# Will this change to a Trainium2 kernel pass its check?

The kernel runs 3 model parts in a row (gemma, jetmoe, whisper) on the 8 cores of one Trainium2 chip. It is written with Tile and Bass and kept as a source tree under src/, which a build step joins into one file. The check builds it, runs it in the instruction-level simulator with the race detector on, and compares the outputs with a reference. The source before the change passes.

## The change

~~~diff
--- a/src/gemma/ffn.py
+++ b/src/gemma/ffn.py
@@ -3,13 +3,14 @@
 from src.common.order import mm
 from src.common.rows import moving
 from src.gemma.config import D, FT, KT, TOK
-CHUNKS = [(n, min(512, D - n)) for n in range(0, D, 512)]
-def to_rows(k, innerT, weight, i, send):
-    for n, w in CHUNKS:
-        ps = k.acc([128, 512])
-        k.matmuls(ps[:, 0:w], ((innerT[:, f, i * 128 : (i + 1) * 128], wf[:, n : n + w]) for f, wf in enumerate(weight)))
-        k.evac(send[:, n : n + w], ps[:, 0:w])
-        yield mm(len(weight), w)
+CHUNK = 384
+HALF = D // 2
+def to_rows(k, innerT, weight, i, send, columns):
+    for n in range(columns.start, columns.stop, CHUNK):
+        ps = k.acc([128, CHUNK])
+        blocks = [weight(f, n) for f in range(innerT.shape[1])]
+        yield from k.steps(ps[:], ((innerT[:, f, i * 128 : (i + 1) * 128], w) for f, w in enumerate(blocks)), CHUNK, 9)
+        k.evac(send[:, n - columns.start : n - columns.start + CHUNK], ps[:])
 def load_hidden(k):
     blocks = []
     for b in range(3):
@@ -20,12 +21,9 @@
         blocks.append(pair)
     return blocks
 def load_down(k):
-    down = []
-    for f in range(0, FT, 3):
-        src = k.ins["gemma_w_down"].rearrange("(f p) d -> p f d", p=128)[:, f : f + 3, :]
-        t = k.stream.load("g_down", [128, 3, D], BF16, src)
-        down += [t[:, j, :] for j in range(3)]
-    return down
+    src = k.ins["gemma_w_down"].rearrange("(f p) d -> p f d", p=128)
+    blocks = [k.stream.load("g_down", [128, FT, CHUNK], BF16, src[:, :, n : n + CHUNK]) for n in range(0, D, CHUNK)]
+    return lambda f, n: blocks[n // CHUNK][:, f, :]
 def hidden(k, hT, blocks, fs, tiles, hid):
     nc, n = k.nc, 128 * len(tiles)
     at = slice(tiles.start * 128, tiles.stop * 128)
--- a/src/gemma/layer.py
+++ b/src/gemma/layer.py
@@ -2,6 +2,7 @@
 from src.common.order import Event
 from src.gemma import attention, ffn, front, qkv, stages
 from src.gemma.config import BLOCKS, D, FT, KT, TT
+from src.gemma.ffn import HALF
 SCATTERED, GATHERED = 9000, 9000
 class Gemma:
     def __init__(self, k):
@@ -11,7 +12,8 @@
         self.v = k.place("g_v", [128, TT, 256], BF16)
         self.mixT = k.place("g_mixT", [128, 2, 512], BF16)
         self.hid = k.place("g_hid", [128, FT, 512], BF16)
-        self.send = [k.place("send", [128, D], BF16, at=4608 * (i % 2)) for i in range(8)]
+        self.send = [k.place("send", [128, D], BF16, at=4608 * (i % 2)) for i in range(4)]
+        self.send2 = [k.place("send", [128, HALF], BF16, at=2304 * (i % 4)) for i in range(8)]
         self.recv = [k.place("recv", [128, D], BF16, at=4608 * (i % 4)) for i in range(8)]
         self.hT = k.place("g_hT", [128, TT, 8, 288], BF16)
         self.ready = [Event() for _ in range(TT)]
@@ -49,7 +51,7 @@
         def rows_out(i):
             attention.mix(k, p[i], self.v, f.rs, i, self.mixT)
             yield 1000
-            yield from ffn.to_rows(k, self.mixT, [self.wo[:, 0, :], self.wo[:, 1, :]], i, self.send[i])
+            yield from ffn.to_rows(k, self.mixT, lambda f, n: self.wo[:, f, n : n + ffn.CHUNK], i, self.send[i], range(D))
             landed = round1.scatter(self.recv[i][:], self.send[i][:])
             k.line.spawn(self.middle(i, landed, round1), rank=1, delay=SCATTERED)
         yield from tile(0)
@@ -86,8 +88,16 @@
         yield from ffn.hidden(*args, range(3, FT), range(0, 4), self.hid)
     def outer(self, round2, after):
         k = self.k
-        for i in range(TT):
-            yield from ffn.to_rows(k, self.hid, self.down, i, self.send[4 + i])
-            landed = round2.scatter(self.recv[4 + i][:], self.send[4 + i][:])
-            k.line.spawn(after(i, landed, self.recv[4 + i]), rank=1, delay=SCATTERED)
+        first = []
+        for half in range(2):
+            cut = range(half * HALF, (half + 1) * HALF)
+            for i in range(TT):
+                send, recv = self.send2[4 * half + i], self.recv[4 + i]
+                yield from ffn.to_rows(k, self.hid, self.down, i, send, cut)
+                landed = round2.scatter(recv[:, cut.start : cut.stop], send[:])
+                if half:
+                    both = [first[i], landed]
+                    k.line.spawn(after(i, lambda both=both: [w() for w in both], recv), rank=1, delay=SCATTERED)
+                else:
+                    first.append(landed)
 
--- a/src/jetmoe/config.py
+++ b/src/jetmoe/config.py
@@ -7,7 +7,7 @@
 SHARED = 176
 SHARED_TILES = ((0, 128), (128, SHARED - 128))
 CAP = 160
-BLOCK = 256
+BLOCK = 384
 SLOT_TILES = ((0, 128), (128, CAP - 128))
 EPS = 1e-5
 CUTS = [(PARTS, 0, 128), (PARTS - 16, 128, WIDTH)]
--- a/src/jetmoe/experts.py
+++ b/src/jetmoe/experts.py
@@ -3,21 +3,21 @@
 from src.common.order import mm
 from src.jetmoe.config import BLOCK, CAP, D, FT, INNER, KT, SLOT_TILES
 def load(k):
-    blocks, down = [], []
+    gate_up, down = [], []
     for f in range(0, INNER, BLOCK):
-        pair = []
+        w = min(BLOCK, INNER - f)
         for name in ("gate", "up"):
-            src = k.ins[f"jetmoe_w_{name}"][0].rearrange("(k p) f -> p k f", p=128)[:, :, f : f + BLOCK]
-            pair.append(k.stream.load(f"m_{name}", [128, KT, BLOCK], BF16, src))
-        blocks.append(pair)
+            src = k.ins[f"jetmoe_w_{name}"][0].rearrange("(k p) f -> p k f", p=128)[:, :, f : f + w]
+            gate_up.append(k.stream.load(f"m_{name}", [128, KT, w], BF16, src))
     for n in range(0, D, BLOCK):
-        src = k.ins["jetmoe_w_down"][0].rearrange("(f p) d -> p f d", p=128)[:, :, n : n + BLOCK]
-        down.append(k.stream.load("m_down", [128, FT, BLOCK], BF16, src))
-    return blocks, down
+        w = min(BLOCK, D - n)
+        src = k.ins["jetmoe_w_down"][0].rearrange("(f p) d -> p f d", p=128)[:, :, n : n + w]
+        down.append(k.stream.load("m_down", [128, FT, w], BF16, src))
+    return [gate_up[n : n + 2] for n in range(0, len(gate_up), 2)], down
 def hidden(k, hgT, blocks, hid):
     nc = k.nc
     for f in range(FT):
-        b, at = divmod(f, 2)
+        b, at = divmod(f, 3)
         ps = k.acc([128, 2, CAP])
         for n, w in enumerate(blocks[b]):
             k.matmuls(ps[:, n, :], ((w[:, kt, at * 128 : at * 128 + 128], hgT[:, kt, :]) for kt in range(KT)))
@@ -28,7 +28,7 @@
 def shrink(k, hid, down, yT, y):
     nc = k.nc
     for n in range(KT):
-        b, at = divmod(n, 2)
+        b, at = divmod(n, 3)
         ps = k.acc([128, CAP])
         k.matmuls(ps[:], ((down[b][:, f, at * 128 : at * 128 + 128], hid[:, f, :]) for f in range(FT)))
         k.evac(yT[:, n, :], ps[:])
--- a/src/plan.py
+++ b/src/plan.py
@@ -38,7 +38,6 @@
     s["c_mask"] = (s["m_hsT0"][0], 1536)
     s["vec_rows"], s["w_rows"] = (s["send"][0], 256), (s["send"][0] + 256, 256)
     s["m_hT"], s["m_yT"] = (s["m_y"][0], 8192), (s["m_hgT"][0], 5120)
-    s["every_y1"] = (s["send"][0], 9216 + 18432)
     s["g_junk"] = (s["g_rot"][0], 4608)
     s["ring"] = (at, (SBUF_BYTES - at) // 64 * 64)
     return s
--- a/src/schedule.py
+++ b/src/schedule.py
@@ -34,7 +34,7 @@
         moe = JetMoe(k, gemma)
         moe.load()
         whisper.load()
-        every_y0 = k.stream.room("every_y0", [128, 8, 4, WIDTH], BF16, fill=True)
+        every = k.stream.room("every", [128, 8, 4, WIDTH], BF16, fill=True)
         rounds = k.exchange
         def main():
             yield from whisper.memory.turn()
@@ -45,18 +45,16 @@
             slots.make(k)
             moe.slots = slots
             yield from gemma.inner()
-            second = rounds.open([*gemma.recv[4:8], moe.h_all], 8)
+            second = rounds.open([*gemma.recv[4:8], moe.h_all], 12)
             yield from gemma.outer(second, moe.take_over(second))
-            third = lambda: rounds.open([*moe.recv, whisper.h_all[0], every_y0], 6)
-            yield from moe.main(third, lambda: k.line.spawn(collected(k, rounds.current, gemma.rows.y0, every_y0, outs[0]), rank=4))
+            third = lambda: rounds.open([*moe.recv, whisper.h_all[0], every], 6)
+            yield from moe.main(third, lambda: k.line.spawn(collected(k, rounds.current, gemma.rows.y0, every, outs[0]), rank=4))
             yield moe.finished[0]
             yield from whisper.main(rounds.current, last_round, moe.y1[0:64, 0, :])
         def last_round():
             yield moe.finished[3]
-            every_y1 = k.place("every_y1", [128, 8, 4, WIDTH], BF16)
-            k.nc.gpsimd.memset(every_y1[:], 0.0)
-            rounds.open([*whisper.buffers, every_y1], SENDS + 1)
-            yield from collected(k, rounds.current, moe.y1, every_y1, outs[1])
+            rounds.open([*whisper.buffers, every], SENDS + 1)
+            yield from collected(k, rounds.current, moe.y1, every, outs[1])
         k.line.spawn(main(), rank=5)
         with tc.manual_schedule(engines={E.PE, E.Pool}):
             k.line.run()
--- a/src/whisper/vectors.py
+++ b/src/whisper/vectors.py
@@ -11,9 +11,9 @@
     for name, n in COLUMNS:
         src = k.ins[f"whisper_{name}"]
         full = n // 128
-        nc.gpsimd.dma_start(out=rows[at : at + full, :], in_=src[0 : full * 128].rearrange("(k p) -> k p", p=128))
+        nc.scalar.dma_start(out=rows[at : at + full, :], in_=src[0 : full * 128].rearrange("(k p) -> k p", p=128))
         if n % 128:
-            nc.gpsimd.dma_start(out=rows[at + full : at + full + 1, 0 : n % 128], in_=src[full * 128 : n].rearrange("(o d) -> o d", o=1))
+            nc.scalar.dma_start(out=rows[at + full : at + full + 1, 0 : n % 128], in_=src[full * 128 : n].rearrange("(o d) -> o d", o=1))
             full += 1
         where[name] = (at, at + full)
         at += full
~~~

## Review

The diff removes every_y1 from src/plan.py, adds send2 halves in src/gemma/layer.py, raises the second round's count from 8 to 12 and reuses one tile named every for two rounds. This look follows those names: where are every, send, rounds.open, scatter, SENDS and collected defined and used across src?

~~~text
$ grep -rnE 'every|rounds?[0-9]?\.(open|current)|def (scatter|open|collected|gather|place|room|load|steps|acc|evac|matmuls)\b|SENDS|"send"|\.send\b' src
src/jetmoe/experts.py:5:def load(k):
src/jetmoe/layer.py:12:        self.send = [k.place("send", [128, D], BF16, at=4608 * (i % 2)) for i in range(TT)]
src/jetmoe/layer.py:22:    def load(self):
src/jetmoe/layer.py:62:            yield from combine.tile(k, i, self.slots, y, self.hsT, self.sd, self.send[i])
src/jetmoe/layer.py:63:            landed = exchange.scatter(self.recv[i][:], self.send[i][:])
src/jetmoe/shared.py:5:def load(k):
src/whisper/selfattn.py:6:def load(k):
src/whisper/cross.py:6:def load(k):
src/whisper/cross.py:13:def attend(k, hT, wq, cols, kT, v, exchange, every):
src/whisper/cross.py:41:            landed = exchange.gather(every[0:TOK], st[0:TOK].rearrange("p a h -> p (a h)"))
src/whisper/cross.py:50:    scale = shares(k, st, every)
src/whisper/cross.py:62:def shares(k, st, every):
src/whisper/cross.py:67:    nc.vector.tensor_copy(other[0:TOK].rearrange("p a h -> p (a h)"), every[0:TOK, sibling, :].rearrange("p o f -> p (o f)"))
src/whisper/layer.py:6:SCATTERED, GATHERED, SENDS = 5000, 5000, 7
src/whisper/layer.py:14:        self.every = k.place("w_every", [128, 8, 16], F32)
src/whisper/layer.py:15:        self.buffers = [*self.h_all, *self.recv, self.every]
src/whisper/layer.py:16:    def load(self):
src/whisper/layer.py:64:        yield from cross.attend(k, k.hT, self.wcq, c, self.memory.kT, self.memory.v, exchange, self.every)
src/whisper/vectors.py:6:def load(k):
src/whisper/memory.py:11:    def load(self):
src/whisper/ffn.py:4:def load(k):
src/schedule.py:11:from src.whisper.layer import SENDS, Whisper
src/schedule.py:13:def collected(k, exchange, mine, every, out):
src/schedule.py:15:    exchange.to_first(every[0:PARTS], mine[0:PARTS])
src/schedule.py:16:    k.nc.gpsimd.tensor_copy(every[0:PARTS, 0], mine[0:PARTS])
src/schedule.py:21:            k.nc.sync.dma_start(out=rows, in_=every[b * 16 : b * 16 + 16, :, i, 0:w])
src/schedule.py:37:        every_y0 = k.stream.room("every_y0", [128, 8, 4, WIDTH], BF16, fill=True)
src/schedule.py:44:            yield from gemma.attend(rounds.open([*gemma.recv[0:4], gemma.hT], 8))
src/schedule.py:48:            second = rounds.open([*gemma.recv[4:8], moe.h_all], 8)
src/schedule.py:50:            third = lambda: rounds.open([*moe.recv, whisper.h_all[0], every_y0], 6)
src/schedule.py:51:            yield from moe.main(third, lambda: k.line.spawn(collected(k, rounds.current, gemma.rows.y0, every_y0, outs[0]), rank=4))
src/schedule.py:53:            yield from whisper.main(rounds.current, last_round, moe.y1[0:64, 0, :])
src/schedule.py:56:            every_y1 = k.place("every_y1", [128, 8, 4, WIDTH], BF16)
src/schedule.py:57:            k.nc.gpsimd.memset(every_y1[:], 0.0)
src/schedule.py:58:            rounds.open([*whisper.buffers, every_y1], SENDS + 1)
src/schedule.py:59:            yield from collected(k, rounds.current, moe.y1, every_y1, outs[1])
src/gemma/stages.py:14:    def load(self):
src/gemma/layer.py:14:        self.send = [k.place("send", [128, D], BF16, at=4608 * (i % 2)) for i in range(8)]
src/gemma/layer.py:19:    def load(self):
src/gemma/layer.py:52:            yield from ffn.to_rows(k, self.mixT, [self.wo[:, 0, :], self.wo[:, 1, :]], i, self.send[i])
(73 lines in all)
~~~

The grep listed 40 of 73 lines: both collected calls and the opens are in src/schedule.py, while the definitions of scatter and open were not among those shown. This look reads the function collected and the main order: what waits for the DMA reads of every before round four may overwrite it?

~~~text
$ cat -n src/schedule.py | sed -n '1,66p'
1	from contextlib import ExitStack
2	from concourse import mybir
3	from src.common.arena import BF16
4	from src.common.kernel import Kernel
5	from src.common.order import Timeline
6	from src.gemma.config import BLOCKS, PARTS, WIDTH
7	from src.gemma.layer import Gemma
8	from src.jetmoe.gates import Slots
9	from src.jetmoe.layer import JetMoe
10	from src.plan import sbuf_map
11	from src.whisper.layer import SENDS, Whisper
12	E = mybir.EngineType
13	def collected(k, exchange, mine, every, out):
14	    columns = out.shape[1]
15	    exchange.to_first(every[0:PARTS], mine[0:PARTS])
16	    k.nc.gpsimd.tensor_copy(every[0:PARTS, 0], mine[0:PARTS])
17	    for b in range(BLOCKS):
18	        w = min(WIDTH, columns - b * WIDTH)
19	        for i in range(4):
20	            rows = out[i * 128 : (i + 1) * 128, b * WIDTH : b * WIDTH + w].rearrange("(r a) n -> a r n", a=16)
21	            k.nc.sync.dma_start(out=rows, in_=every[b * 16 : b * 16 + 16, :, i, 0:w])
22	    yield 0
23	def run(tc, ins, outs):
24	    with ExitStack() as stack:
25	        k = Kernel(tc, stack, sbuf_map(), ins, outs)
26	        k.line = Timeline()
27	        gemma, whisper = Gemma(k), Whisper(k)
28	        whisper.load_vectors()
29	        gemma.rows.load()
30	        slots = Slots(k)
31	        whisper.memory.load()
32	        gemma.load()
33	        gemma.load_ffn()
34	        moe = JetMoe(k, gemma)
35	        moe.load()
36	        whisper.load()
37	        every_y0 = k.stream.room("every_y0", [128, 8, 4, WIDTH], BF16, fill=True)
38	        rounds = k.exchange
39	        def main():
40	            yield from whisper.memory.turn()
41	            whisper.prepare()
42	            yield from whisper.remember()
43	            gemma.prepare()
44	            yield from gemma.attend(rounds.open([*gemma.recv[0:4], gemma.hT], 8))
45	            slots.make(k)
46	            moe.slots = slots
47	            yield from gemma.inner()
48	            second = rounds.open([*gemma.recv[4:8], moe.h_all], 8)
49	            yield from gemma.outer(second, moe.take_over(second))
50	            third = lambda: rounds.open([*moe.recv, whisper.h_all[0], every_y0], 6)
51	            yield from moe.main(third, lambda: k.line.spawn(collected(k, rounds.current, gemma.rows.y0, every_y0, outs[0]), rank=4))
52	            yield moe.finished[0]
53	            yield from whisper.main(rounds.current, last_round, moe.y1[0:64, 0, :])
54	        def last_round():
55	            yield moe.finished[3]
56	            every_y1 = k.place("every_y1", [128, 8, 4, WIDTH], BF16)
57	            k.nc.gpsimd.memset(every_y1[:], 0.0)
58	            rounds.open([*whisper.buffers, every_y1], SENDS + 1)
59	            yield from collected(k, rounds.current, moe.y1, every_y1, outs[1])
60	        k.line.spawn(main(), rank=5)
61	        with tc.manual_schedule(engines={E.PE, E.Pool}):
62	            k.line.run()
63	            rounds.close()
64	        print(f"PE timeline: {k.line.now / 1e3:.0f} us, waiting {k.line.stalls / 1e3:.0f} us")
~~~

The reads of every in collected are sync DMAs at src/schedule.py:21, and nothing in that file shows a wait on them; rounds is k.exchange (line 38), and the tiles every_y0 and every_y1 are among the outs of rounds.open (lines 50 and 58). This look asks which file defines to_first, and which lines there define the methods open, scatter, gather and close.

~~~text
$ grep -rnE 'def (to_first|open|scatter|gather|close|take_over|steps|room|place|acc|stream)\b|class ' src
src/jetmoe/gates.py:4:class Slots:
src/jetmoe/layer.py:8:class JetMoe:
src/jetmoe/layer.py:28:    def take_over(self, round2):
src/whisper/layer.py:7:class Whisper:
src/whisper/memory.py:5:class Memory:
src/gemma/stages.py:4:class Rows:
src/gemma/layer.py:6:class Gemma:
src/gemma/front.py:6:class Front:
src/gemma/front.py:14:    def room(self):
src/common/arena.py:11:class Arena:
src/common/arena.py:18:    def place(self, name, shape, dtype, at=0):
src/common/stream.py:2:class Stream:
src/common/stream.py:9:    def room(self, name, shape, dtype, fill=False):
src/common/order.py:5:class Event:
src/common/order.py:8:class Timeline:
src/common/consts.py:4:class Consts:
src/common/exchange.py:8:class Round:
src/common/exchange.py:15:    def scatter(self, recv, send):
src/common/exchange.py:17:    def gather(self, every, mine):
src/common/exchange.py:21:    def to_first(self, every, mine):
src/common/exchange.py:33:class Exchange:
src/common/exchange.py:36:    def open(self, outs, sends):
src/common/exchange.py:41:    def close(self):
src/common/kernel.py:10:class Kernel:
src/common/kernel.py:22:    def place(self, name, shape, dtype, at=0):
src/common/kernel.py:24:    def acc(self, shape, dtype=F32, ring=(0, 1, 2, 3)):
src/common/kernel.py:40:    def steps(self, out, pairs, columns, every=6):
src/build.py:43:class Module:
src/build.py:112:            self.edit(n.lineno, line.index(n.name.encode(), line.index(b"class " if isinstance(n, ast.ClassDef) else b"def ", n.col_offset) + 4), n.name, self.prefix + n.name)
src/build.py:181:    def place(name):
~~~

The grep put open, scatter, to_first and close in src/common/exchange.py:8-41. This look reads that file: how does a Round count its sends, what does open touch and wait for in its outs, and can a reader still pending on every block or be overtaken by the next round?

~~~text
$ cat -n src/common/exchange.py | sed -n '1,60p'
1	from concourse import mybir
2	from concourse.replica_groups import get_cc_xor_peer_info
3	Pool = mybir.EngineType.Pool
4	ALL = [list(range(8))]
5	SCATTER = "R (S a) d -> S (R a) d"
6	GATHER = "R p f -> S p R f"
7	GATHER_ROWS = "R (b a) n -> S (R a) (b n)"
8	class Round:
9	    def __init__(self, tc, cc):
10	        self.tc, self.cc, self.free = tc, cc, list(cc.sems)
11	    def _send(self, out, in_, **pattern):
12	        sem = self.free.pop(0)
13	        n = self.cc.remote_dma_broadcast_einops(out, in_, remote_sem=sem, **pattern)
14	        return lambda: self.cc.wait_inc(sem, n, acquire=[out])
15	    def scatter(self, recv, send):
16	        return self._send(recv, send, rearrange=SCATTER, sizes={"S": 8})
17	    def gather(self, every, mine):
18	        return self._send(every, mine, repeat=GATHER)
19	    def gather_rows(self, every, mine, blocks):
20	        return self._send(every, mine, repeat=GATHER_ROWS, sizes={"b": blocks})
21	    def to_first(self, every, mine):
22	        sem = self.free.pop(0)
23	        for arm in self.tc.SwitchCoreId([Pool]):
24	            rank = arm.logical % 8
25	            peers = {r: get_cc_xor_peer_info(arm.logical, rank ^ r, node_id_4=arm.node_id_4) for r in range(8) if r != rank}
26	            if rank:
27	                to = peers[0]
28	                self.cc.remote_dma(
29	                    every[:, rank], mine, remote_sem=sem, pid=to.peer_pid, routing_id=to.peer_routing_id, dma_engine_mask=to.peer_dma_mask)
30	            else:
31	                self.cc.wait_entry_barrier(synchronizes=[every])
32	                self.cc.wait_inc(sem, sum(p.peer_dma_mask.bit_count() for p in peers.values()), acquire=[every])
33	class Exchange:
34	    def __init__(self, tc):
35	        self.tc, self.context = tc, None
36	    def open(self, outs, sends):
37	        self.close()
38	        self.context = self.tc.collective(replica_groups=ALL, shared_outs=[t[:, :] if len(t.shape) == 2 else t[:] for t in outs], sems=sends)
39	        self.current = Round(self.tc, self.context.__enter__())
40	        return self.current
41	    def close(self):
42	        if self.context:
43	            assert not self.current.free, f"{len(self.current.free)} sends of the round are missing"
44	            self.context.__exit__(None, None, None)
45	            self.context = None
~~~

In src/common/exchange.py each send pops one semaphore (line 12), close asserts none is left (line 43), and rank 0 alone runs wait_entry_barrier in to_first (line 31); what orders pending readers is not shown there. The diff's to_rows now calls k.steps with an open k.acc. How does src/common/kernel.py reuse PSUM banks, and where does steps yield?

~~~text
$ cat -n src/common/kernel.py | sed -n '1,70p'
1	import concourse.bass as bass
2	from concourse import mybir
3	from src.common.arena import Arena, F32
4	from src.common.consts import Consts
5	from src.common.exchange import Exchange
6	from src.common.order import mm
7	from src.common.stream import Stream
8	ACT = mybir.ActivationFunctionType
9	ALU = mybir.AluOpType
10	class Kernel:
11	    X = mybir.AxisListType.X
12	    ds = staticmethod(bass.ds)
13	    float32 = F32
14	    def __init__(self, tc, stack, spans, ins, outs):
15	        self.tc, self.nc, self.ins, self.outs = tc, tc.nc, ins, outs
16	        self.arena = Arena(tc, stack, spans)
17	        self.stream = Stream(tc.nc, self.arena, "ring")
18	        self.exchange = Exchange(tc)
19	        self.consts = Consts(tc.nc, self.arena)
20	        self.pool_id = tc.nc.gpsimd.partition_id()
21	        self.flip = 0
22	    def place(self, name, shape, dtype, at=0):
23	        return self.arena.place(name, shape, dtype, at)
24	    def acc(self, shape, dtype=F32, ring=(0, 1, 2, 3)):
25	        return self.arena.bank(ring, shape, dtype)
26	    def fold(self, shape):
27	        return self.arena.bank((4, 5), shape, F32)
28	    def tr(self, shape, dtype=mybir.dt.bfloat16, ring=(6, 7)):
29	        return self.arena.bank(ring, shape, dtype)
30	    def evac(self, out, in_):
31	        self.flip += 1
32	        if self.flip % 2:
33	            self.nc.scalar.copy(out, in_)
34	        else:
35	            self.nc.vector.tensor_copy(out, in_)
36	    def matmuls(self, out, pairs):
37	        pairs = list(pairs)
38	        for n, (lhsT, rhs) in enumerate(pairs):
39	            self.nc.tensor.matmul(out, lhsT, rhs, start=n == 0, stop=n == len(pairs) - 1)
40	    def steps(self, out, pairs, columns, every=6):
41	        pairs = list(pairs)
42	        for n, (lhsT, rhs) in enumerate(pairs):
43	            self.nc.tensor.matmul(out, lhsT, rhs, start=n == 0, stop=n == len(pairs) - 1)
44	            if n % every == every - 1 and n < len(pairs) - 1:
45	                yield mm(every, columns)
46	        yield mm((len(pairs) - 1) % every + 1, columns)
~~~

steps yields after every ninth matmul while more remain (src/common/kernel.py:44), and acc takes a bank of ring 0 to 3 through arena.bank (line 25); how banks recycle was not in those lines. This look shows Arena, placed in src/common/arena.py by the earlier class list: what waits do placing and banking impose?

~~~text
$ grep -rnE '^\s*(def|return|self|for|if|else|elif|while|class|[a-z_, ]+ ?[+]?=|yield|assert|with|import|from|[A-Z0-9_, ]+ =).*' src/common/arena.py
1:import concourse.bass as bass
2:from concourse import mybir
3:F32 = mybir.dt.float32
4:BF16 = mybir.dt.bfloat16
5:I32 = mybir.dt.int32
6:KB = 1024
7:SBUF_BYTES = 206 * KB
8:BANK = 2 * KB
9:def width(dtype):
10:    return 2 if dtype == BF16 else 4
11:class Arena:
12:    def __init__(self, tc, stack, spans):
13:        self.tc, self.spans = tc, spans
14:        self.pool = stack.enter_context(tc.tile_pool(name="arena", bufs=1))
15:        self.banks = stack.enter_context(tc.tile_pool(name="banks", bufs=1, space=bass.MemoryType.PSUM))
16:        self.turn = {}
17:        self.count = 0
18:    def place(self, name, shape, dtype, at=0):
19:        offset, size = self.spans[name]
20:        need = width(dtype)
21:        for n in shape[1:]:
23:        assert at + need <= size, f"{name}: {at} + {need} > {size}"
24:        assert offset + size <= SBUF_BYTES, f"{name} ends at {offset + size}"
25:        return self.raw(name, shape, dtype, offset + at)
26:    def raw(self, name, shape, dtype, offset):
27:        self.count += 1
28:        full = [128, *shape[1:]]
29:        t = self.pool.tile(full, dtype, name=f"{name}_{self.count}", offset=offset)
30:        return t
31:    def bank(self, ring, shape, dtype=F32):
32:        i = self.turn.get(ring, 0)
33:        self.turn[ring] = i + 1
34:        self.count += 1
35:        return self.banks.tile([128, *shape[1:]], dtype, name=f"ps{self.count}", offset=ring[i % len(ring)] * BANK)
~~~

Stream is built on the arena's span named ring (src/common/kernel.py:17). This look reads src/common/stream.py: in what order are the loads placed in the ring, on which queue, and what does room with fill=True write into the tile every?

~~~text
$ cat -n src/common/stream.py | sed -n '1,40p'
1	from src.common.arena import width
2	class Stream:
3	    def __init__(self, nc, arena, span):
4	        self.nc, self.arena = nc, arena
5	        self.base, self.size = arena.spans[span]
6	        self.cursor = 0
7	    def restart(self):
8	        self.cursor = 0
9	    def room(self, name, shape, dtype, fill=False):
10	        t = self._next(name, shape, dtype)
11	        if fill:
12	            self.nc.vector.memset(t[:], 0.0)
13	        else:
14	            self.nc.vector.memset(t[0:1, 0, 0:1], 0.0)
15	        return t
16	    def _next(self, name, shape, dtype):
17	        need = width(dtype)
18	        for n in shape[1:]:
19	            need *= n
20	        need = (need + 63) // 64 * 64
21	        if self.cursor + need > self.size:
22	            self.cursor = 0
23	        t = self.arena.raw(name, shape, dtype, self.base + self.cursor)
24	        self.cursor += need
25	        return t
26	    def load(self, name, shape, dtype, *sources):
27	        t = self._next(name, shape, dtype)
28	        for s in sources:
29	            out, in_ = s if isinstance(s, tuple) else (lambda t: t[: shape[0]], s)
30	            self.nc.sync.dma_start(out=out(t), in_=in_)
31	        return t
~~~

src/common/stream.py shows loads on sync in call order (line 30), placement at a cursor that returns to 0 on overflow (lines 21-22), and a vector memset of all of a filled room (line 12). Arena.bank rotates banks without looking at open accumulations (src/common/arena.py:32-35). The ring layout depends on sizes: which loads, rooms, restarts and constants set it, and who else uses BLOCK or CHUNKS?

~~~text
$ grep -rnE 'stream\.|[^_]restart|CHUNKS|[^A-Z_]BLOCK[^S_]|^(D|KT|FT|TT|INNER|D, |KT, |FT, |[A-Z]+, [A-Z, ]+|F|WIDTH|PARTS|BLOCKS|TOK|SBUF_BYTES|CAP|E|FF|HID|FH) = ' src
src/jetmoe/experts.py:4:from src.jetmoe.config import BLOCK, CAP, D, FT, INNER, KT, SLOT_TILES
src/jetmoe/experts.py:7:    for f in range(0, INNER, BLOCK):
src/jetmoe/experts.py:10:            src = k.ins[f"jetmoe_w_{name}"][0].rearrange("(k p) f -> p k f", p=128)[:, :, f : f + BLOCK]
src/jetmoe/experts.py:11:            pair.append(k.stream.load(f"m_{name}", [128, KT, BLOCK], BF16, src))
src/jetmoe/experts.py:13:    for n in range(0, D, BLOCK):
src/jetmoe/experts.py:14:        src = k.ins["jetmoe_w_down"][0].rearrange("(f p) d -> p f d", p=128)[:, :, n : n + BLOCK]
src/jetmoe/experts.py:15:        down.append(k.stream.load("m_down", [128, FT, BLOCK], BF16, src))
src/jetmoe/config.py:2:D = 2048
src/jetmoe/config.py:3:KT = D // 128
src/jetmoe/config.py:4:TT = 4
src/jetmoe/config.py:5:INNER = 2816
src/jetmoe/config.py:6:FT = INNER // 128
src/jetmoe/config.py:9:CAP = 160
src/jetmoe/layer.py:7:SCATTERED, GATHERED = 9000, 9000
src/jetmoe/layer.py:26:        k.stream.restart()
src/jetmoe/shared.py:8:    return k.stream.load("s_gu", [128, KT, 2, SHARED], BF16, *w)
src/jetmoe/shared.py:10:    return [k.stream.load("s_sd", [n, D], BF16, k.ins["jetmoe_w_sd"][at : at + n, :]) for at, n in SHARED_TILES]
src/whisper/selfattn.py:7:    w = {n: k.stream.load(f"w_{n}", [128, KT, MINE], BF16, k.ins[f"whisper_w_{n}"].rearrange("(k p) f -> p k f", p=128)) for n in "qkv"}
src/whisper/selfattn.py:9:    o = k.stream.load(
src/whisper/cross.py:7:    q = k.stream.load("w_cq", [128, KT, MINE], BF16, k.ins["whisper_w_cq"].rearrange("(k p) f -> p k f", p=128))
src/whisper/cross.py:9:    o = k.stream.load(
src/whisper/config.py:1:D = 1280
src/whisper/config.py:2:KT = D // 128
src/whisper/config.py:3:TOK = 96
src/whisper/config.py:9:FT = HIDDEN // 128
src/whisper/config.py:14:BLOCKS, WIDTH = 4, 384
src/whisper/config.py:15:PARTS = BLOCKS * 16
src/whisper/layer.py:6:SCATTERED, GATHERED, SENDS = 5000, 5000, 7
src/whisper/ffn.py:5:    up = k.stream.load("w_up", [128, KT, HIDDEN], BF16, k.ins["whisper_w_up"].rearrange("(k p) f -> p k f", p=128))
src/whisper/ffn.py:6:    down = k.stream.load("w_down", [128, FT, D], BF16, k.ins["whisper_w_down"].rearrange("(f p) d -> p f d", p=128))
src/schedule.py:12:E = mybir.EngineType
src/schedule.py:37:        every_y0 = k.stream.room("every_y0", [128, 8, 4, WIDTH], BF16, fill=True)
src/gemma/config.py:1:D = 2304
src/gemma/config.py:2:KT = D // 128
src/gemma/config.py:3:TOK = 512
src/gemma/config.py:4:TT = TOK // 128
src/gemma/config.py:7:FT = HIDDEN // 128
src/gemma/config.py:9:BLOCKS, WIDTH = 6, 384
src/gemma/config.py:10:PARTS = BLOCKS * 16
src/gemma/layer.py:5:SCATTERED, GATHERED = 9000, 9000
(49 lines in all)
~~~

INNER is 2816 and D 2048 in src/jetmoe/config.py, so blocks of 384 leave last blocks of 128 columns; src/jetmoe/layer.py:26 restarts the ring; in this output BLOCK is used in experts.py alone, but 9 of 49 lines were cut. src/schedule.py hands third to moe.main and the result of moe.take_over to gemma.outer: in what order does src/jetmoe/layer.py load, open round three and use the expert tiles?

~~~text
$ cat -n src/jetmoe/layer.py | sed -n '1,75p'
1	from src.common import rows
2	from src.common.arena import BF16
3	from src.common.kernel import ALU
4	from src.common.order import Event
5	from src.jetmoe import combine, dispatch, experts, gates, shared
6	from src.jetmoe.config import BLOCKS, CAP, CUTS, D, EPS, FT, KT, PARTS, SHARED_TILES, TT, WIDTH
7	SCATTERED, GATHERED = 9000, 9000
8	class JetMoe:
9	    def __init__(self, k, gemma):
10	        self.k, self.gemma = k, gemma
11	        self.h_all = k.place("m_h_all", [128, TT, 2304], BF16)
12	        self.send = [k.place("send", [128, D], BF16, at=4608 * (i % 2)) for i in range(TT)]
13	        self.recv = [k.place("recv", [128, D], BF16, at=4608 * i) for i in range(TT)]
14	        self.hsT = [k.place(f"m_hsT{m}", [128, 512], BF16) for m in range(2)]
15	        self.y1 = k.place("g_own", [PARTS, TT, WIDTH], BF16)
16	        self.ready = [Event() for _ in range(TT)]
17	        self.finished = [Event() for _ in range(TT)]
18	        self.shared = [Event() for _ in range(TT)]
19	    @property
20	    def gain(self):
21	        return self.gemma.cols[:, 36:54]
22	    def load(self):
23	        k = self.k
24	        self.w = shared.load(k)
25	        self.blocks, self.down = experts.load(k)
26	        k.stream.restart()
27	        self.sd = shared.load_down(k)
28	    def take_over(self, round2):
29	        k, g = self.k, self.gemma
30	        def stage(i, landed, recv):
31	            landed()
32	            k.line.hold(8)
33	            yield from g.rows.last(i, recv)
34	            x = g.rows.y0[0:PARTS, i, :]
35	            h = k.place("g_h", [128, WIDTH], BF16, at=768 * (i % 2))
36	            yield from rows.rms(k, h[0:PARTS, :], x, g.rows.st[4 + i], CUTS, D, EPS)
37	            arrived = round2.gather_rows(self.h_all[:, i, :], h[0:PARTS, :], BLOCKS)
38	            k.line.hold()
39	            yield 100, GATHERED
40	            arrived()
41	            k.line.fire(self.ready[i], 0)
42	            k.line.spawn(self.share(i), rank=8)
43	        return stage
44	    def share(self, i):
45	        if i:
46	            yield self.shared[i - 1]
47	        yield from shared.tile(self.k, self.h_all, i, self.gain, self.w, self.hsT)
48	        self.k.line.fire(self.shared[i], 0)
49	    def main(self, round3, sent):
50	        k = self.k
51	        hgT = k.place("m_hgT", [128, KT, CAP], BF16)
52	        hid = k.place("m_hidT", [128, FT, CAP], BF16)
53	        yT = k.place("m_yT", [128, KT, CAP], BF16)
54	        y = [k.place("m_y", [128, D], BF16, at=4096 * m) for m in range(2)]
55	        yield self.ready[TT - 1]
56	        yield from dispatch.taken(k, self.h_all, self.slots, self.gain, hgT)
57	        yield self.shared[TT - 1]
58	        yield from experts.hidden(k, hgT, self.blocks, hid)
59	        yield from experts.shrink(k, hid, self.down, yT, y)
60	        exchange = round3()
61	        for i in range(TT):
62	            yield from combine.tile(k, i, self.slots, y, self.hsT, self.sd, self.send[i])
63	            landed = exchange.scatter(self.recv[i][:], self.send[i][:])
64	            if i == 0:
65	                sent()
66	            k.line.spawn(self.finish(i, landed), rank=1 if i == 0 else 6, delay=SCATTERED)
67	    def finish(self, i, landed):
68	        k = self.k
69	        landed()
70	        ps = k.fold([128, WIDTH])[0:PARTS, :]
71	        rows.fold(k, ps, self.recv[i], BLOCKS, WIDTH, D)
72	        k.nc.vector.tensor_tensor(self.y1[0:PARTS, i, :], ps, self.gemma.rows.y0[0:PARTS, i, :], ALU.add)
73	        yield 800
74	        k.line.fire(self.finished[i], 0)
~~~

src/jetmoe/layer.py:58-60 runs hidden and shrink before round3(), and line 26 restarts the ring after the resized blocks, so sd, the loads of whisper.load and every keep their offsets. Twelve sends in round two are eight scatters plus four gather_rows (line 37). The diff drops an alias from src/plan.py: which spans share bytes with send or the ring, where every now lives to the end?

~~~text
$ cat -n src/plan.py | sed -n '1,50p'
1	from src.common.arena import KB, SBUF_BYTES
2	CONSTS = (
3	    ("c_ramp", 1024), ("c_row", 32), ("c_ident", 256), ("c_ident32", 512), ("c_fold", 480), ("c_fold0", 480), ("c_fold1", 480),
4	    ("c_same", 512), ("vec_cols", 256), ("w_cols", 384), ("w_bv", 640), ("w_bias", 2304),
5	)
6	ROWS = (
7	    ("g_own", 3072), ("g_x1", 6144), ("g_y0", 3072), ("g_gain", 1536), ("g_row", 256), ("g_h", 1536), ("g_shard", 1152), ("row_junk", 768), ("row_sum", 1536),
8	    ("g_stat", 32),
9	)
10	SLOTS = (("m_small", 512), ("m_pick", 1280), ("m_back0", 1024), ("m_back1", 1024), ("m_hsT0", 1024), ("m_hsT1", 1024))
11	ATTENTION = (
12	    ("g_qT", 2048), ("g_kT", 2048), ("g_v", 2048), ("g_mixT", 2048), ("cosT", 2048), ("sinT", 2048), ("cos_in", 1024), ("sin_in", 1024),
13	    ("g_rot", 4096), ("g_th", 3072), ("g_p", 3072), ("g_pT", 1536), ("g_cs", 1024), ("g_soft", 128),
14	)
15	FFN = (("g_hid", 9216), ("g_gelu", 4096), ("gap", 8320), ("m_tri", 512), ("m_scaled", 1280), ("m_hs", 704), ("m_silu", 1408))
16	EXPERT = (("m_hgT", 5120), ("m_hidT", 7040), ("m_y", 8192), ("m_act", 1280))
17	WHISPER = (
18	    ("w_x", 1536), ("w_hT", 1920), ("w_qT", 576), ("w_kT", 576), ("w_v", 640), ("w_sc", 1920), ("w_p", 3072), ("w_pT", 2304), ("w_mix", 640),
19	    ("w_mixT", 576), ("w_part", 2560), ("w_hid", 960), ("w_small", 512), ("w_st", 64), ("w_tail", 192), ("w_mask", 384),
20	)
21	TRAFFIC = (("w_h", 3 * 3072), ("w_recv", 3 * 2560), ("w_every", 512))
22	def stack(spans, base, items):
23	    for name, size in items:
24	        spans[name] = (base, size)
25	        base += (size + 31) // 32 * 32
26	    return base
27	def sbuf_map():
28	    s = {}
29	    at = 0
30	    for items in (CONSTS, ROWS, SLOTS, (("w_ckT", 4608), ("w_cv", 3840), ("send", 9216), ("recv", 18432))):
31	        at = stack(s, at, items)
32	    regions = (
33	        ((("g_hT", 18432),), (("m_h_all", 18432),), TRAFFIC),
34	        (ATTENTION, FFN, EXPERT, WHISPER, (("c_tmp", 1024), ("c_tmp2", 32), ("g_junk", 4608))),
35	    )
36	    for region in regions:
37	        at = max(stack(s, at, items) for items in region)
38	    s["c_mask"] = (s["m_hsT0"][0], 1536)
39	    s["vec_rows"], s["w_rows"] = (s["send"][0], 256), (s["send"][0] + 256, 256)
40	    s["m_hT"], s["m_yT"] = (s["m_y"][0], 8192), (s["m_hgT"][0], 5120)
41	    s["every_y1"] = (s["send"][0], 9216 + 18432)
42	    s["g_junk"] = (s["g_rot"][0], 4608)
43	    s["ring"] = (at, (SBUF_BYTES - at) // 64 * 64)
44	    return s
~~~

src/plan.py:36-43 stacks the ring above the regions, so no span shown there shares its bytes; send is 9216 bytes. Open remain reuse of every between rounds and release of send2 sources. Where do lib's collective, its entry barrier and its remote DMAs order shared_outs, sources and semaphores?

~~~text
$ grep -rnE 'def (collective|wait_entry_barrier|remote_dma|remote_dma_broadcast_einops|wait_inc|_?exit_barrier|_?entry_barrier)\b|shared_outs|local_sem|class .*(Collective|CC)' lib/concourse
(library or docs, not printed)
~~~

The output, cut at 40 of 196 lines, pointed to lib/concourse/tile_rust.pyi:672 and 828, comments that mention sends with local_sem=; quad_alltoall.py:736 names TileCollectiveContext. This look reads around line 828: does the collective's entry barrier wait for earlier readers of shared_outs, must a sender wait for it, and what frees the source of a send?

~~~text
$ cat -n lib/concourse/tile_rust.pyi | sed -n '775,854p'
(library or docs, not printed)
~~~

The lines of lib/concourse/tile_rust.pyi that were read list pool and barrier signatures; they did not show whether a collective's entry barrier waits for readers, whether a sender waits for it, or what frees a send's source. Those points stay open and are weighed as likely covered. What does the check on the changed kernel return?

## Verdict

1. The change splits Gemma's second scatter into two column halves, loads down weights by column, enlarges JetMoe blocks to 384, reuses one every tile for rounds three and four, and moves the vector DMAs to the scalar queue.
2. Count: round two sends eight scatters plus four gather_rows (src/jetmoe/layer.py:37), which equals 12, so the assert at src/common/exchange.py:43 holds. Each send has its own semaphore (line 12).
3. Ring: src/jetmoe/layer.py:26 restarts it after the resized blocks, so later tiles keep their offsets; hidden and shrink (lines 58-59) precede round3 (line 60). Blocks of 384 end in 128 columns for 2816 and 2048.
4. Memory: src/plan.py:36-43 puts the ring above the other regions. Four halves of 2304 bytes fill send's 9216. Release of a source before its overwrite is open, likely by Tile's completion semaphore.
5. PSUM: g_hid's 9216 bytes allow FT of at most 9, so steps yields only after the last matmul. The evac now follows that yield; four acc calls by another coroutine there would recycle the bank (src/common/arena.py:31-35). Timeline was not read: open, likely harmless.
6. Weightiest: round four's remote writes into every against the sync reads at src/schedule.py:21. They formerly hit another tile. The code that orders them now was not read, so this is open, likely covered because every is in shared_outs. Stale y0 is overwritten where rank 0 reads.
7. The scalar DMA order was not opened. The outcome is likely a pass.

Forecast: passes.

## The check

~~~text
tile_stack_gemma_jetmoe_whisper.py: 33 modules, 1391 lines
Relative error of output 0 in the simulator: 6.394e-03
Relative error of output 1 in the simulator: 7.468e-03
Relative error of output 2 in the simulator: 9.029e-03
1 passed
~~~

## What the pass rests on

The run answered that the changed kernel passes, with all three relative errors below 1e-2. The split second scatter rests on src/gemma/layer.py joining first[i] with landed before the consumer reads recv. Where does lib/concourse/tile.py define wait_inc and acquire?

~~~text
$ grep -rnE 'def wait_inc|acquire|def wait_entry_barrier|def remote_dma|shared_outs|never waited|not waited|without a wait' lib/concourse/tile.py
(library or docs, not printed)
~~~

The grep pointed to lib/concourse/tile.py:629-801: the matched lines name acquire= and acquire_for_writing=, and the asserts at lines 980 and 1124 refuse, for remote_dma_broadcast_einops and remote_dma, a destination whose tensor is not in shared_outs. This look reads lines 612-690 of lib/concourse/tile.py.

~~~text
$ cat -n lib/concourse/tile.py | sed -n '612,690p'
(library or docs, not printed)
~~~

This look reads the wait_inc docstring in lib/concourse/tile.py at 725-804, the lines to which the grep pointed: does a wait also cover other instructions?

~~~text
$ cat -n lib/concourse/tile.py | sed -n '725,804p'
(library or docs, not printed)
~~~

By the wait_inc docstring (lib/concourse/tile.py:739-742), what a core later reads or writes in a buffer that its peers wrote and that acquire names waits for the announced arrivals. Which lines of src read recv in rows.last and rows.fold?

~~~text
$ grep -rnE 'def (last|fold|rms|first)\b|recv|rows\.fold|fold\(' src
src/jetmoe/layer.py:13:        self.recv = [k.place("recv", [128, D], BF16, at=4608 * i) for i in range(TT)]
src/jetmoe/layer.py:30:        def stage(i, landed, recv):
src/jetmoe/layer.py:33:            yield from g.rows.last(i, recv)
src/jetmoe/layer.py:63:            landed = exchange.scatter(self.recv[i][:], self.send[i][:])
src/jetmoe/layer.py:70:        ps = k.fold([128, WIDTH])[0:PARTS, :]
src/jetmoe/layer.py:71:        rows.fold(k, ps, self.recv[i], BLOCKS, WIDTH, D)
src/whisper/layer.py:13:        self.recv = [k.place("w_recv", [128, D], BF16, at=2560 * i) for i in range(3)]
src/whisper/layer.py:15:        self.buffers = [*self.h_all, *self.recv, self.every]
src/whisper/layer.py:40:        landed = exchange.scatter(self.recv[n][:, 0:columns], part[:])
src/whisper/layer.py:44:        ps = steps.summed(k, self.recv[n], columns)
src/whisper/steps.py:48:def summed(k, recv, columns):
src/whisper/steps.py:49:    out = k.fold([128, WIDTH])[0:PARTS, :]
src/whisper/steps.py:51:        rows.fold(k, out, recv, BLOCKS, WIDTH, D)
src/whisper/steps.py:57:            out[:, a:e], k.consts.fold_at(16 * b, PARTS, half), recv[:, at : at + e - a], start=n == 0, stop=n == len(pieces) - 1)
src/schedule.py:44:            yield from gemma.attend(rounds.open([*gemma.recv[0:4], gemma.hT], 8))
src/schedule.py:48:            second = rounds.open([*gemma.recv[4:8], moe.h_all], 12)
src/schedule.py:50:            third = lambda: rounds.open([*moe.recv, whisper.h_all[0], every], 6)
src/gemma/stages.py:20:    def summed(self, i, recv):
src/gemma/stages.py:21:        ps = self.k.fold([128, WIDTH])[0:PARTS, :]
src/gemma/stages.py:22:        rows.fold(self.k, ps, recv, BLOCKS, WIDTH, D)
src/gemma/stages.py:24:    def middle(self, i, recv, cols, send):
src/gemma/stages.py:27:        y = self.summed(i, recv)
src/gemma/stages.py:35:    def last(self, i, recv):
src/gemma/stages.py:36:        y = self.summed(i, recv)
src/gemma/layer.py:17:        self.recv = [k.place("recv", [128, D], BF16, at=4608 * (i % 4)) for i in range(8)]
src/gemma/layer.py:55:            landed = round1.scatter(self.recv[i][:], self.send[i][:])
src/gemma/layer.py:78:        yield from self.rows.middle(i, self.recv[i], self.cols[:, 18:36], send)
src/gemma/layer.py:95:                send, recv = self.send2[4 * half + i], self.recv[4 + i]
src/gemma/layer.py:97:                landed = round2.scatter(recv[:, cut.start : cut.stop], send[:])
src/gemma/layer.py:100:                    k.line.spawn(after(i, lambda both=both: [w() for w in both], recv), rank=1, delay=SCATTERED)
src/common/rows.py:14:def fold(k, out, recv, blocks, width, columns):
src/common/rows.py:18:            out[:, 0:w], k.consts.fold_at(ROWS * b, out.shape[0]), recv[:, b * width : b * width + w],
src/common/rows.py:34:def rms(k, h, x, st, cuts, width, eps):
src/common/exchange.py:15:    def scatter(self, recv, send):
src/common/exchange.py:16:        return self._send(recv, send, rearrange=SCATTER, sizes={"S": 8})
src/common/kernel.py:26:    def fold(self, shape):
src/plan.py:21:TRAFFIC = (("w_h", 3 * 3072), ("w_recv", 3 * 2560), ("w_every", 512))
src/plan.py:30:    for items in (CONSTS, ROWS, SLOTS, (("w_ckT", 4608), ("w_cv", 3840), ("send", 9216), ("recv", 18432))):
~~~

The earlier list named src/gemma/stages.py as home of the class Rows. This look reads its lines: what does last do with recv?

~~~text
$ cat -n src/gemma/stages.py | sed -n '1,60p'
1	from src.common import rows
2	from src.common.arena import BF16, F32
3	from src.gemma.config import BLOCKS, D, EPS, PARTS, WIDTH
4	class Rows:
5	    def __init__(self, k):
6	        self.k = k
7	        place = lambda name, dtype, bytes_: [k.place(name, [PARTS, WIDTH], dtype, at=bytes_ * i) for i in range(4)]
8	        self.x, self.y0 = (k.place(n, [PARTS, 4, WIDTH], BF16) for n in ("g_own", "g_y0"))
9	        self.x1 = place("g_x1", F32, 1536)
10	        self.st = [k.place("g_row", [128, 8], F32, at=32 * i) for i in range(8)]
11	        self.gain = {}
12	        for n, name in enumerate(("a2", "m2")):
13	            self.gain[name] = k.place("g_gain", [PARTS, WIDTH], BF16, at=768 * n)
14	    def load(self):
15	        k = self.k
16	        rows.own(k, self.x, k.ins["gemma_x"], BLOCKS, WIDTH)
17	        for name, g in self.gain.items():
18	            rows.spread(k, g, k.ins[f"gemma_g_{name}"], BLOCKS, WIDTH)
19	            k.nc.vector.tensor_scalar_add(g[0:PARTS, :], g[0:PARTS, :], 1.0)
20	    def summed(self, i, recv):
21	        ps = self.k.fold([128, WIDTH])[0:PARTS, :]
22	        rows.fold(self.k, ps, recv, BLOCKS, WIDTH, D)
23	        return ps
24	    def middle(self, i, recv, cols, send):
25	        k = self.k
26	        new = self.x1[i][0:PARTS, :]
27	        y = self.summed(i, recv)
28	        yield from rows.residual(k, new, y, self.x[0:PARTS, i, :], self.gain["a2"][0:PARTS, :], self.st[i], D, EPS)
29	        h = k.place("g_h", [128, WIDTH], BF16, at=768 * (i % 2))
30	        yield from rows.rms(k, h[0:PARTS, :], new, self.st[i], [(PARTS, 0, WIDTH)], D, EPS)
31	        yield 100, 1800
32	        out = k.place("g_shard", [128, 288], BF16, at=576 * (i % 2))
33	        rows.shard(k, out[:], h[0:PARTS, :], cols.rearrange("p (b j) -> p j b", b=BLOCKS), BLOCKS, WIDTH)
34	        send(out[:])
35	    def last(self, i, recv):
36	        y = self.summed(i, recv)
37	        yield from rows.residual(
38	            self.k, self.y0[0:PARTS, i, :], y, self.x1[i][0:PARTS, :], self.gain["m2"][0:PARTS, :], self.st[4 + i], D, EPS)
~~~

src/gemma/stages.py:35-36 and src/common/rows.py:14-18 showed that last folds recv in column blocks, and src/jetmoe/layer.py:31-33 has landed() ahead of it. Both halves' waits therefore precede the fold. Does moving the first half's wait behind that read, with its count still announced, make the check fail?

The split scatter is safe because the callable passed to after, the stage that take_over returned, runs both first[i] and landed before rows.last folds recv (src/gemma/layer.py:100, src/jetmoe/layer.py:31-33). The wait for first[i] makes reads of columns 0 to 1151 follow the peers' arrivals. The patch calls it after the fold, so its count is still announced, but the fold's reads of those columns follow at most other waits. The first half has likely landed by then, so the failure is likely a RaceCondition between a remote write of recv and the fold's read, not wrong values.

~~~diff
--- a/src/gemma/layer.py
+++ b/src/gemma/layer.py
@@ -97,7 +97,7 @@
                 landed = round2.scatter(recv[:, cut.start : cut.stop], send[:])
                 if half:
                     both = [first[i], landed]
-                    k.line.spawn(after(i, lambda both=both: [w() for w in both], recv), rank=1, delay=SCATTERED)
+                    k.line.spawn(after(i, both, recv), rank=1, delay=SCATTERED)
                 else:
                     first.append(landed)
 
--- a/src/jetmoe/layer.py
+++ b/src/jetmoe/layer.py
@@ -28,9 +28,10 @@
     def take_over(self, round2):
         k, g = self.k, self.gemma
         def stage(i, landed, recv):
-            landed()
+            landed[1]()
             k.line.hold(8)
             yield from g.rows.last(i, recv)
+            landed[0]()
             x = g.rows.y0[0:PARTS, i, :]
             h = k.place("g_h", [128, WIDTH], BF16, at=768 * (i % 2))
             yield from rows.rms(k, h[0:PARTS, :], x, g.rows.st[4 + i], CUTS, D, EPS)
~~~

The build likely succeeds and the simulator likely stops with a RaceCondition on a Gemma recv tile, between a peer's first-half write and the fold's read on a core that has not waited for it.

~~~text
tile_stack_gemma_jetmoe_whisper.py: 33 modules, 1392 lines
E   concourse.bass_interp.WorkerRaceCondition: Worker process crashed during simulation: 1 (exit code 1), 2 (exit code 1), 5 (exit code 1), 6 (exit code 1), 8 (exit code 1)
E   Worker 1 raised bass_rust.RaceCondition: Multi-core race on recv_49_170: prior op issued by core 0, current op issued by core 0 (detected on core 0)
E   READ(recv_49_170) without proper synchronization with prior op WRITE(recv_49_170) that updates collective_0_88 to 18, but this READ only waited on collective_0_88 >= 16.
E   Prior Instruction I-1959 :  PL RemoteDMABroadcastHostgenTriggerAnt wait:S[monotonic_255]>=R[Pool_monotonic_255_cnt] out=[dt.bfloat16@recv_49_170_set:[[2304, 128], [1, 1152]]] in=[dt.bfloat16@send_37_158_set:[[1152, 128], [1, 1152]]] contiguous_bytes=2304 remote_sem=101 remote_sem_name=collective_0_88 local_sem_update=SyncUpdate(sync_type='semaphore', id=135, ant_name='DMAHOSTGEN2_88', update_mode='sem-add-imm', update_value=16, update_reg=None) src_stride_d=4194304 src_stride_i=262144 src_stride_j=0 dst_stride_s=4194304 dst_stride_i=262144 dst_stride_j=0 dim_i=16 dim_j=1 dst_shared=False cce=0 cce_dtype=0 replica_group_size=8 port_peer_only=False  layer=timed_kernel
E   Current Instruction I-2164 :  PE Matmult wait:S[DMAHOSTGEN1_88]>=48 out=[dt.float32@ps384_2163_set:[[384, 96], [1, 384]]] in=[dt.bfloat16@recv_49_170_set:[[2304, 128], [1, 384]], dt.bfloat16@c_fold_7_115_set+112:[[240, 128], [1, 96]]] start_tensor_calc=True stop_tensor_calc=False tile_size=(128, 128) tile_position=(0, 0) ldweights=False  layer=timed_kernel
E   Prior WRITE AP: PhysicalAccessPattern(ap=[[2304, 16], [1, 1152]], offset=0, dtype=dt.bfloat16, dynamic_ap_info=None, memref='recv_49_170', memsetref='recv_49_170_set', shape_register=None, bass_ap=None)
E   Current READ AP: PhysicalAccessPattern(ap=[[2304, 128], [1, 384]], offset=0, dtype=dt.bfloat16, dynamic_ap_info=None, memref='recv_49_170', memsetref='recv_49_170_set', shape_register=None, bass_ap=None)
E   Shadow view of prior WRITE:1133
E   Shadow view of current READ:735
E   Prior Instruction Traceback:
E     File "test_sim_stack_gemma_jetmoe_whisper.py", line 1161, in test_tile_stack_gemma_jetmoe_whisper
E       _rtest()
E     File "test_sim_stack_gemma_jetmoe_whisper.py", line 867, in test_tile_stack_gemma_jetmoe_whisper
E       _ret = tile_stack_gemma_jetmoe_whisper_kernel(tc, ins, outs)
E     File "src/main.py:8, in tile_stack_gemma_jetmoe_whisper_kernel
E       schedule__run(tc, ins, outs)
E     File "src/schedule.py:60, in schedule__run
E       k.line.run()
E     File "src/common/order.py:30, in run
E       said = next(thread[2])
E     File "src/schedule.py:49, in main
E       yield from gemma.outer(second, moe.take_over(second))
E     File "src/gemma/layer.py:97, in outer
E       landed = round2.scatter(recv[:, cut.start : cut.stop], send[:])
E     File "src/common/exchange.py:16, in scatter
E       return self._send(recv, send, rearrange=common_exchange__SCATTER, sizes={"S": 8})
E     File "src/common/exchange.py:13, in _send
E       n = self.cc.remote_dma_broadcast_einops(out, in_, remote_sem=sem, **pattern)
E     File "concourse/tile.py", line 989, in remote_dma_broadcast_einops
E     File "concourse/bass.py", line 830, in remote_dma_broadcast_einops
E   Current Instruction Traceback:
E     File "test_sim_stack_gemma_jetmoe_whisper.py", line 1161, in test_tile_stack_gemma_jetmoe_whisper
E       _rtest()
E     File "test_sim_stack_gemma_jetmoe_whisper.py", line 867, in test_tile_stack_gemma_jetmoe_whisper
E       _ret = tile_stack_gemma_jetmoe_whisper_kernel(tc, ins, outs)
E     File "src/main.py:8, in tile_stack_gemma_jetmoe_whisper_kernel
E       schedule__run(tc, ins, outs)
E     File "src/schedule.py:60, in schedule__run
...
E     File "src/common/rows.py:17, in common_rows__fold
E       k.nc.tensor.matmul(
E   caused by RuntimeError: in instruction I-2164: OpDebugInfo(OpDebugInfoData { op_name: None, tensorizer_id: None, filename: Some("tile_stack_gemma_jetmoe_whisper.py"), lineno: Some(338), bass_funcname: Some("common_rows__fold"), kernel_name: Some("test_tile_stack_gemma_jetmoe_whisper:timed_kernel"), 
E   (The other workers' errors are in this exception's `raised`, and on stderr.)
1 failed
~~~

## Why

In the passing change, src/gemma/layer.py fills each Gemma recv tile of round two by two scatters, one per column half, each with its own semaphore. The stage in src/jetmoe/layer.py calls the waits for both halves before rows.last folds recv. The second run bears this out: with the first half's wait moved behind the fold, a RaceCondition on recv_49_170 was raised. A PE Matmult read columns 0 to 383, and the message says that it only waited on collective_0_88 >= 16, while core 0's own scatter of columns 0 to 1151 updates it to 18. The runs do not isolate the shared tile every, send2, the PSUM banks, the ring or the scalar queue.

Where the waits for all scatters into a Gemma recv tile preceded its fold, the check passed; where the first half's wait followed the fold, it failed.

Read before the verdict: src/schedule.py:1-66, src/common/exchange.py:1-60, src/common/kernel.py:1-70, src/common/stream.py:1-40, src/jetmoe/layer.py:1-75, src/plan.py:1-50, lib/concourse/tile_rust.pyi:775-854.
